# Will this change to a Trainium2 kernel pass its check?

The kernel runs 4 model parts in a row (lintf, samvit, mingru, tinystar) on the 8 cores of one Trainium2 chip. It is written with Tile and Bass and kept as a source tree under src/, which a build step joins into one file. The check builds it, runs it in the instruction-level simulator with the race detector on, and compares the outputs with a reference. The source before the change passes.

## The change

~~~diff
--- a/src/schedule.py
+++ b/src/schedule.py
@@ -80,9 +80,9 @@
         with p.section("tinystar"):
             t_query.prepare(p)
             p.stream.through("t.vn")
-            q, k, hT = t_query.stage(p)
+            q, k, v = t_query.stage(p)
             exchange.gather(p, "y2", p.gathered["y2"], t("m.y2"), None)
-            mT = t_attend.stage(p, q, k, hT)
+            mT = t_attend.stage(p, q, k, v)
             h2 = t_mlp.project(p, mT)
             h2s = exchange.gather(p, "h2s", t("t.h2s"), t("t.h2T").rearrange("p k r -> p (k r)"), h2)
             warm.spin(p, 6, 12)
--- a/src/tinystar/attend.py
+++ b/src/tinystar/attend.py
@@ -56,10 +56,10 @@
         d = p.dve.after(k).tensor_copy(t("t.mT")[64 * par : 64 * par + 64, :, :].rearrange("p j b -> p b j"), by_seq[:, :, 6 * par : 6 * par + 6])
     bank.free = d
     return d
-def stage(p, q, k, hT):
+def stage(p, q, k, v):
     groups = range(C.GROUPS)
     raw = [scores(p, g, q, k) for g in groups]
-    new = new_values(p, hT)
+    new = new_values(p, v)
     tops = [highest(p, g, raw[g]) for g in groups]
     marks = [raised(p, g, tops[g]) for g in groups]
     v = keep_values(p, new)
--- a/src/tinystar/query.py
+++ b/src/tinystar/query.py
@@ -53,18 +53,21 @@
             dst, part = t("t.qq")[lo : lo + 64, :, first : first + 6], src[lo : lo + 64, :, :].rearrange("p k r -> p r k")
             marks.append(p.act.after(s, p.zeros).copy(dst, part) if src is swapped else p.dve.after(s, p.zeros).tensor_copy(dst, part))
     p.bank[0].free = marks
-    return marks, new_key(p, hT), hT
+    return marks, new_key(p, hT), new_rows(p, hT)
 def new_key(p, hT):
     t, kb = p.t, p.bank[2]
     wk = t("t.wk").rearrange("p k a e -> p k (a e)")
     k = chain(p, kb.ap[:, 0:B], cols_by(t("t.hT"), wk, slice(0, 128)) + [bias_col(p, t("t.rows"), C.ROW_K, slice(0, 128), B)], [hT, p.doubled])
     kb.free = p.act.after(k).copy(t("t.kT")[64:128, :, 2, 64], kb.ap[64:128, 0:B])
     return kb.free
-def new_values(p, hT):
-    t, marks, vb = p.t, [], p.bank[1]
+def new_rows(p, hT):
+    t, vb = p.t, p.bank[3]
     steps = rows_by(t("t.hT"), t("t.wv"), slice(0, 64)) + [bias_row(p, t("t.rows"), C.ROW_V, slice(0, 64), B)]
     v = chain(p, vb.ap[:B, 0:64], steps, [hT, vb.free])
-    vb.free = v = p.dve.after(v).tensor_copy(t("t.vnew"), vb.ap[:B, 0:64])
+    vb.free = p.act.after(v).copy(t("t.vnew"), vb.ap[:B, 0:64])
+    return vb.free
+def new_values(p, v):
+    t, marks = p.t, []
     for bank, seqs in ((0, range(0, 8)), (1, range(8, B))):
         for b in seqs:
             lane = p.pe.after(v, p.bank[bank].free)
~~~

## Review

The change moves the value projection from attend's stage into query's stage, from bank 1 to bank 3, and its copy from DVE to ACT. What do the stage and new_values functions in query.py do before the change, and which banks are taken there?

~~~text
$ cat -n src/tinystar/query.py | sed -n '1,80p'
1	from src.common.isa import ALU, FN
2	from src.common.mm import bias_col, bias_row, chain, cols_by, rows_by
3	from src.common.norm import centred, statistics
4	from src.common.turn import bf16
5	from src.common.vectors import JOINED, REPEATED, SIX, columns
6	from src.common.warm import spin
7	from src.tinystar import config as C
8	B = C.SEQS
9	def prepare(p):
10	    t, pool = p.t, p.pool
11	    parts = [(t("t.wide"), JOINED), (t("t.wide"), SIX), (t("t.tall"), [slice(0, 128)])]
12	    p.cols_t = columns(p, t("t.cols"), parts, 7, None, p.act)
13	    pool.tensor_copy(t("t.swap")[:, 0:64], t("ident")[:, 64:128])
14	    pool.tensor_copy(t("t.swap")[:, 64:128], t("ident")[:, 0:64])
15	    pool.tensor_copy(t("t.sel"), t("t.pick"))
16	    p.act.engine.preload_act_table(FN.Exp)
17	    p.zeros = [pool.memset(t("t.qq"), 0.0), pool.memset(t("t.pr")[:, :, 1, 320:384], 0.0)]
18	def affine(p, out, src, tiles, gain, bias, mark):
19	    four = p.t("t.cols")[:, tiles : tiles + 24].rearrange("p (k v) -> p k v", v=4)
20	    column = lambda v: four[:, :, v : v + 1].to_broadcast([128, 6, B])
21	    m = p.dve.after(mark).tensor_tensor(p.t("t.hf"), src, column(gain), ALU.mult)
22	    return p.dve.after(m).tensor_tensor(out, p.t("t.hf"), column(bias), ALU.add)
23	def turned(p, xn, tiles, bank, mark):
24	    dst = bf16(p.bank[bank])[:, 0 : 6 * B]
25	    for n, s in enumerate(tiles):
26	        lane = p.pe.after(mark, p.bank[bank].free)
27	        m = (lane if n == 5 else lane.quiet).transpose(dst[:, n * B : n * B + B], xn[:, s], p.t("ident")[:B, :B])
28	    return m, dst.rearrange("p (k r) -> p k r", k=6)
29	def stage(p):
30	    t, cols = p.t, p.t("t.cols")
31	    x = t("m.y2")[:B, :]
32	    root = statistics(p, x, C.CHUNKS, t("stat"), t("mean"), t("root")[:, 0:1], C.EPS, None)
33	    xn = centred(p, t("t.xn")[:, 0:512], x, t("mean"), t("root")[:, 0:1], root)
34	    spin(p, 6, 4)
35	    m, src = turned(p, t("t.xn")[:, 0:512], REPEATED, 0, xn)
36	    hT = affine(p, t("t.hT"), src, C.TILES_A, C.GAIN_A, C.BIAS_A, [m, p.cols_t])
37	    p.bank[0].free = hT
38	    p.doubled = p.dve.tensor_copy(t("t.wk")[:, :, 1, :], t("t.wk")[:, :, 0, :])
39	    p.stream.through("t.down", after=hT)
40	    spin(p, 6, 1)
41	    q, qb = None, p.bank[1]
42	    for j in range(6):
43	        q = chain(p, qb.ap[:, j * B : j * B + B], cols_by(t("t.hT"), t("t.wq"), slice(j * 128, j * 128 + 128)), hT)
44	    out = qb.ap[:, 0 : 6 * B].rearrange("p (k r) -> p k r", k=6)
45	    bias = cols[:, C.BIAS_Q : C.BIAS_Q + 6].rearrange("p (k a) -> p k a", a=1).to_broadcast([128, 6, B])
46	    q = p.dve.after(q).tensor_tensor(t("t.hf"), out, bias, ALU.add)
47	    q = p.dve.after(q).tensor_scalar(t("t.qT"), t("t.hf"), C.SCALE, None, ALU.mult)
48	    s = chain(p, p.bank[0].ap[:, 0 : 6 * B], [(t("t.swap"), t("t.qT").rearrange("p k r -> p (k r)"))], [q, p.bank[0].free])
49	    swapped = p.bank[0].ap[:, 0 : 6 * B].rearrange("p (k r) -> p k r", k=6)
50	    marks = []
51	    for lo, even, odd in ((0, t("t.qT"), swapped), (64, swapped, t("t.qT"))):
52	        for first, src in ((0, even), (6, odd)):
53	            dst, part = t("t.qq")[lo : lo + 64, :, first : first + 6], src[lo : lo + 64, :, :].rearrange("p k r -> p r k")
54	            marks.append(p.act.after(s, p.zeros).copy(dst, part) if src is swapped else p.dve.after(s, p.zeros).tensor_copy(dst, part))
55	    p.bank[0].free = marks
56	    return marks, new_key(p, hT), hT
57	def new_key(p, hT):
58	    t, kb = p.t, p.bank[2]
59	    wk = t("t.wk").rearrange("p k a e -> p k (a e)")
60	    k = chain(p, kb.ap[:, 0:B], cols_by(t("t.hT"), wk, slice(0, 128)) + [bias_col(p, t("t.rows"), C.ROW_K, slice(0, 128), B)], [hT, p.doubled])
61	    kb.free = p.act.after(k).copy(t("t.kT")[64:128, :, 2, 64], kb.ap[64:128, 0:B])
62	    return kb.free
63	def new_values(p, hT):
64	    t, marks, vb = p.t, [], p.bank[1]
65	    steps = rows_by(t("t.hT"), t("t.wv"), slice(0, 64)) + [bias_row(p, t("t.rows"), C.ROW_V, slice(0, 64), B)]
66	    v = chain(p, vb.ap[:B, 0:64], steps, [hT, vb.free])
67	    vb.free = v = p.dve.after(v).tensor_copy(t("t.vnew"), vb.ap[:B, 0:64])
68	    for bank, seqs in ((0, range(0, 8)), (1, range(8, B))):
69	        for b in seqs:
70	            lane = p.pe.after(v, p.bank[bank].free)
71	            out = p.bank[bank].ap[64:65, (b % 8) * 64 : (b % 8) * 64 + 64]
72	            m = (lane if b == seqs[-1] else lane.quiet).matmul(out, t("ident")[:B, b : b + 1], t("t.vnew"), start=True, stop=True)
73	        marks.append((bank, seqs, m))
74	    return marks
75	def keep_values(p, marks):
76	    for bank, seqs, m in marks:
77	        src = p.bank[bank].ap[64:65, 0 : 64 * len(seqs)].rearrange("p (b e) -> p b e", e=64)
78	        dst = p.t("t.vn")[64:65, seqs[0] : seqs[-1] + 1, 5, :]
79	        p.bank[bank].free = p.act.after(m, p.stream.mark("t.vn")).copy(dst, src)
80	    return [p.bank[bank].free for bank, _, _ in marks]
~~~

src/tinystar/attend.py is the file whose stage loses the projection. Which banks, engines and waits do its scores, highest and raised functions use?

~~~text
$ cat -n src/tinystar/attend.py | sed -n '1,74p'
1	from src.common.isa import ALU, FN, X, XY
2	from src.common.turn import bf16
3	from src.tinystar import config as C
4	from src.tinystar.query import keep_values, new_values
5	from src.tinystar.residual import early
6	SIZES = (384, 321)
7	MIX = 3
8	def scores(p, g, q, k):
9	    t, pair = p.t, p.pairs[1 + g]
10	    for s in range(C.PER_GROUP):
11	        b, out = C.PER_GROUP * g + s, slice(C.PAD * s, C.PAD * s + C.PAD)
12	        for half in range(2):
13	            lo = 64 * half
14	            lane = p.pe.after(q, k, p.bank[2 + 2 * g].free, p.bank[3 + 2 * g].free)
15	            last = s == 3 and half == 1
16	            m = (lane if last else lane.quiet).matmul(pair[out, half, 0:384], t("t.qq")[lo : lo + 64, b, :], t("t.kT")[lo : lo + 64, b, :, :].rearrange("p i n -> p (i n)"), start=True, stop=True)
17	    return m
18	def highest(p, g, m):
19	    return p.dve.after(m).tensor_reduce(p.t("t.top")[:, g : g + 1], p.pairs[1 + g][:, :, 0:384], XY, ALU.max, negate=True)
20	def raised(p, g, top):
21	    t, pair = p.t, p.pairs[1 + g]
22	    for half, n in enumerate(SIZES):
23	        m = p.act.after(top, p.zeros).activation(t("t.pr")[:, g, half, 0:n], pair[:, half, 0:n], FN.Exp, bias=t("t.top")[:, g : g + 1], accum_out=t("t.tot")[:, g, half : half + 1])
24	    p.bank[2 + 2 * g].free = p.bank[3 + 2 * g].free = m
25	    return m
26	def weights(p, g, m):
27	    t, bank = p.t, p.bank[2 + 2 * g]
28	    dst = bf16(bank)[:, 0:768].rearrange("p (j r) -> p j r", j=6)
29	    for j in range(6):
30	        lane = p.pe.after(m, bank.free)
31	        a = (j // 2) * 128
32	        k = (lane if j == 5 else lane.quiet).transpose(dst[:, j, :], t("t.pr")[:, g, j % 2, a : a + 128], t("ident"))
33	    bank.free = p.dve.after(k).tensor_copy(t("t.prT")[:, g, :, :], dst)
34	    return bank.free
35	def values(p, g, m, v):
36	    t, out = p.t, p.bank[MIX].ap[:, 64 * g : 64 * g + 64]
37	    for j in range(6):
38	        n = 128 if j < 5 else 65
39	        for s in range(C.PER_GROUP):
40	            b, rows = C.PER_GROUP * g + s, slice(C.PAD * s, C.PAD * s + C.PAD)
41	            lane = p.pe.after(m, p.stream.mark("t.vn"), v if j == 5 else None, p.bank[MIX].free)
42	            last = j == 5 and s == 3
43	            r = (lane if last else lane.quiet).matmul(out[rows, :], t("t.prT")[:n, g, j, rows], t("t.vn")[:n, b, j, :], start=j == 0, stop=j == 5)
44	    return r
45	def collected(p, m, inv):
46	    t, bank = p.t, p.bank[0]
47	    src = p.bank[MIX].ap[:, 0:192].rearrange("p (g e) -> p g e", g=3)
48	    d = p.dve.after(m, inv).tensor_tensor(t("t.mix"), src, t("t.inv").rearrange("p (g a) -> p g a", a=1).to_broadcast([128, 3, 64]), ALU.mult)
49	    p.bank[MIX].free = d
50	    dst = bf16(bank)[0:64, 0:384]
51	    for g in range(C.GROUPS):
52	        lane = p.pe.after(d, bank.free)
53	        k = (lane if g == 2 else lane.quiet).transpose(dst[:, 128 * g : 128 * g + 128], t("t.mix")[:, g, :], t("ident"))
54	    by_seq = dst.rearrange("p (b r) -> p b r", r=C.PAD)
55	    for par in range(2):
56	        d = p.dve.after(k).tensor_copy(t("t.mT")[64 * par : 64 * par + 64, :, :].rearrange("p j b -> p b j"), by_seq[:, :, 6 * par : 6 * par + 6])
57	    bank.free = d
58	    return d
59	def stage(p, q, k, hT):
60	    groups = range(C.GROUPS)
61	    raw = [scores(p, g, q, k) for g in groups]
62	    new = new_values(p, hT)
63	    tops = [highest(p, g, raw[g]) for g in groups]
64	    marks = [raised(p, g, tops[g]) for g in groups]
65	    v = keep_values(p, new)
66	    by_keys = [weights(p, 0, marks[0])]
67	    for g in groups:
68	        if g < 2:
69	            by_keys.append(weights(p, g + 1, marks[g + 1]))
70	        else:
71	            early(p)
72	        m = values(p, g, by_keys[g], v)
73	    d = p.dve.after(marks[-1]).tensor_reduce(p.t("t.inv"), p.t("t.tot"), X, ALU.add)
74	    return collected(p, m, p.dve.after(d).reciprocal(p.t("t.inv"), p.t("t.inv")))
~~~

src/schedule.py gives the order of the sections. What is issued before the tinystar section?

~~~text
$ cat -n src/schedule.py | sed -n '1,80p'
1	from contextlib import ExitStack
2	from src.common import consts, exchange, outputs, slots, warm
3	from src.common.program import Program
4	from src.lintf import attend as l_attend
5	from src.lintf import loads as l_loads
6	from src.lintf import mix as l_mix
7	from src.lintf import mlp as l_mlp
8	from src.lintf import plan as l_plan
9	from src.mingru import loads as m_loads
10	from src.mingru import mlp as m_mlp
11	from src.mingru import plan as m_plan
12	from src.mingru import scan as m_scan
13	from src.mingru import windows as m_windows
14	from src.samvit import attend as s_attend
15	from src.samvit import loads as s_loads
16	from src.samvit import mlp as s_mlp
17	from src.samvit import plan as s_plan
18	from src.samvit import scores as s_scores
19	from src.tinystar import attend as t_attend
20	from src.tinystar import keys as t_keys
21	from src.tinystar import loads as t_loads
22	from src.tinystar import mlp as t_mlp
23	from src.tinystar import plan as t_plan
24	from src.tinystar import query as t_query
25	from src.tinystar import total as t_total
26	PLAN = [*consts.PLAN, *slots.PLAN, *l_plan.PLAN, *s_plan.PLAN, *m_plan.PLAN, *t_plan.PLAN]
27	def fill(p, core):
28	    first, second = s_loads.batches(p, core)
29	    m_own, m_late = m_loads.batches(p)
30	    vec, kn, vn, t_first, t_late = t_loads.batches(p, core)
31	    p.stream.add_first(first[:2] + m_own[:1] + [vec])
32	    for batches in (first[2:], second, m_own[1:], [kn], m_late, t_first, [vn], t_late):
33	        p.stream.add(batches)
34	def run(tc, ins, outs):
35	    with ExitStack() as stack, tc.manual_schedule():
36	        p = Program(tc, ins, outs, PLAN, stack)
37	        t, nc = p.t, p.nc
38	        p.stream.add(l_loads.batches(p))
39	        side = nc.vector.snap(nc.vector.partition_id() // 4)
40	        p.gathered = slots.gathered(p)
41	        with p.section("lintf"):
42	            p.stream.through("l.up0")
43	            core = nc.sync.partition_id()
44	            fill(p, core)
45	            p.stream.through("t.vec")
46	            consts.make(p)
47	            nc.gpsimd.remote_dma_hostgen_rebase()
48	            k, mine = l_attend.stage(p)
49	            states = exchange.gather(p, "states", t("l.states"), t("l.mine").rearrange("p j f -> p (j f)"), mine)
50	            p.stream.through("l.down1", after=states.here)
51	            y = l_mlp.stage(p, l_mix.stage(p, k, states))
52	            warm.spin(p, 0, 10)
53	            rows = exchange.swap(p, "rows", t("l.pair")[:, 0, :], t("l.pair")[:, 1, :], y)
54	            p.stream.through("s.far", after=rows.here)
55	        with p.section("samvit"):
56	            s_attend.prepare(p)
57	            qk, v = s_attend.stage(p, side)
58	            m_windows.prepare(p)
59	            mT = s_scores.stage(p, qk, v)
60	            heads = exchange.swap(p, "heads", t("s.other"), t("s.mT").rearrange("p j r -> p (j r)"), mT)
61	            p.stream.through("s.down1", after=heads.here)
62	            s_mlp.early(p, mT)
63	            part = s_mlp.stage(p, heads)
64	            halves = exchange.scatter(p, "halves", t("s.halves"), t("s.part"), part, "R (m S j) c -> S (R m j) c", m=4, j=4)
65	            p.stream.through("m.gate", after=halves.here)
66	        with p.section("mingru"):
67	            m_scan.prepare(p)
68	            t_keys.turn(p, range(0, 12), (4, 5, 6, 7), t_keys.double(p))
69	            piece, y1 = m_windows.stage(p, None)
70	            pieces = exchange.gather(p, "pieces", t("m.pieces"), t("m.piece").rearrange("p k r -> p (k r)"), piece)
71	            p.stream.through("m.up", after=pieces.here)
72	            warm.spin(p, 1, 18)
73	            g = m_scan.stage(p, pieces)
74	            trail = exchange.scatter(p, "trail", t("m.gT"), t("m.g"), g)
75	            p.stream.through("m.down", after=trail.here)
76	            m_mlp.early(p)
77	            warm.spin(p, 1, 12)
78	            m_mlp.stage(p, trail)
79	            exchange.to_first(p, "outs", [(p.gathered["y0"], t("l.pair")[:, 1, :]), (p.gathered["y1"], t("m.y1"))], y1)
80	        with p.section("tinystar"):
~~~

Lines 64 to 67 of query.py showed the old projection on bank 1 with a DVE copy. Hazards now: the place of t.vnew, stale free marks of banks 1 and 3, and ACT or PE order. Where does the plan place t.vnew?

~~~text
$ cat -n src/tinystar/plan.py | sed -n '1,56p'
1	from src.common.arena import pack
2	from src.common.isa import BF16, F32
3	FIRST, A, M, S = "l_attend", "t_attend", "t_mlp", "t_sum"
4	PLAN = [
5	    *pack("const", 12192, (FIRST, S), [
6	        ("t.wide", (4, 768), BF16),
7	        ("t.tall", (9, 128), BF16),
8	        ("t.cols", (128, 58), F32),
9	        ("t.rows", (4, 768), BF16),
10	        ("t.eighth", (2, 768), BF16),
11	        ("t.pick", (12, 96), F32),
12	        ("t.sel", (12, 96), BF16),
13	        ("t.swap", (128, 128), BF16),
14	    ]),
15	    *pack("w4", 0, (FIRST, A), [
16	        ("t.kn", (128, 12, 6, 64), BF16),
17	        ("t.vn", (128, 12, 6, 64), BF16),
18	        ("t.kT", (128, 12, 3, 128), BF16),
19	    ]),
20	    *pack("w1", 36864, ("s_attend", A), [
21	        ("t.wq", (128, 6, 768), BF16),
22	        ("t.wk", (128, 6, 2, 64), BF16),
23	        ("t.wv", (128, 6, 64), BF16),
24	    ]),
25	    *pack("w2", 20480, ("m_scan", S), [
26	        ("t.wo", (128, 6, 768), BF16),
27	        ("t.up", (128, 6, 384), BF16),
28	        ("t.down", (128, 3, 768), BF16),
29	    ]),
30	    *pack("act", 2048, (A, S), [
31	        ("t.xn", (12, 768), BF16),
32	        ("t.hT", (128, 6, 12), BF16),
33	        ("t.hf", (128, 6, 12), F32),
34	        ("t.qT", (128, 6, 12), BF16),
35	        ("t.qq", (128, 12, 32), BF16),
36	        ("t.yT", (128, 6, 12), BF16),
37	        ("t.vnew", (12, 64), BF16),
38	        ("t.top", (128, 3), F32),
39	        ("t.tot", (128, 3, 2), F32),
40	        ("t.inv", (128, 3), F32),
41	        ("t.mix", (128, 3, 64), BF16),
42	        ("t.mT", (128, 6, 12), BF16),
43	        ("t.h2T", (128, 6, 12), BF16),
44	        ("t.x1", (12, 768), BF16),
45	        ("t.hid", (128, 3, 96), BF16),
46	    ]),
47	    *pack("w2", 0, (A, S), [
48	        ("t.pr", (128, 3, 2, 384), BF16),
49	        ("t.prT", (128, 3, 6, 128), BF16),
50	    ]),
51	    *pack("w2", 9216, (M, S), [
52	        ("t.part", (96, 768), BF16),
53	        ("t.y", (96, 96), BF16),
54	        ("t.sum", (96, 96), F32),
55	    ]),
56	]
~~~

Line 37 of plan.py placed t.vnew in the act region from t_attend to t_sum. How does src/common/arena.py place tiles?

~~~text
$ cat -n src/common/arena.py | sed -n '1,51p'
1	from concourse import mybir
2	from src.common.isa import BF16, F32
3	STAGES = ("l_attend", "l_mlp", "s_attend", "s_mlp", "m_scan", "m_gates", "m_mlp", "t_attend", "t_mlp", "t_sum")
4	SIZES = {
5	    "const": 18176,
6	    "w1": 49152,
7	    "w2": 61440,
8	    "w3": 11264,
9	    "w4": 27648,
10	    "recv": 17408,
11	    "act": 22528,
12	}
13	START = {}
14	for _name, _size in SIZES.items():
15	    START[_name] = sum(SIZES[k] for k in START)
16	TOTAL = sum(SIZES.values())
17	WIDTH = {BF16: 2, F32: 4}
18	def pack(region, start, span, items):
19	    out, at = [], start
20	    for name, shape, dtype in items:
21	        free = WIDTH[dtype]
22	        for n in shape[1:]:
23	            free *= n
24	        out.append((name, START[region] + at, free, shape, dtype, (STAGES.index(span[0]), STAGES.index(span[1]))))
25	        at += (free + 31) // 32 * 32
26	    assert at <= SIZES[region], f"{region}: {at} bytes packed, {SIZES[region]} in the region"
27	    return out
28	def check(plan):
29	    assert len({p[0] for p in plan}) == len(plan), "two tensors of one name"
30	    for i, (a, at, n, _, _, span) in enumerate(plan):
31	        for b, bt, m, _, _, other in plan[:i]:
32	            if at < bt + m and bt < at + n and span[0] <= other[1] and other[0] <= span[1]:
33	                raise AssertionError(f"{a} and {b} share bytes in one stage")
34	class Arena:
35	    def __init__(self, tc, plan, stack):
36	        check(plan)
37	        nc = self.nc = tc.nc
38	        base = (nc.sbuf_base + 63) // 64 * 64
39	        pad = base - nc.sbuf_base
40	        stack.enter_context(nc.sbuf_tensor("arena", [128, TOTAL + pad], mybir.dt.uint8))
41	        self.plan = {p[0]: p for p in plan}
42	        self.base, self.placed = base, {}
43	        self.pairs = [stack.enter_context(nc.psum_tensor(f"pair{i}", [128, 2, 512], F32)) for i in range(4)]
44	    def ap(self, name):
45	        if name not in self.placed:
46	            _, at, _, shape, dtype, _ = self.plan[name]
47	            self.placed[name] = self.nc.alloc_sbuf_tensor_at(name, list(shape), dtype, offset=self.base + at)
48	        t = self.placed[name]
49	        return t[tuple(slice(None) for _ in shape_of(t))]
50	def shape_of(t):
51	    return t.shape
~~~

Lines 8 to 25 of attend.py showed scores waiting for the free marks of banks 2 and 3, and raised replacing them. How does src/common/program.py define the banks, the pairs and their free marks?

~~~text
$ cat -n src/common/program.py | sed -n '1,50p'
1	from contextlib import contextmanager
2	from src.common.arena import Arena
3	from src.common.lanes import EPOCH, Lane
4	from src.common.stream import Stream
5	class Bank:
6	    def __init__(self, ap):
7	        self.ap, self.free = ap, None
8	class Program:
9	    def __init__(self, tc, ins, outs, plan, stack):
10	        self.tc, self.nc = tc, tc.nc
11	        nc = tc.nc
12	        self.ins = {k: v[tuple(slice(None) for _ in v.shape)] for k, v in ins.items()}
13	        self.outs = [v[:, :] for v in outs]
14	        engines = dict(pe=nc.tensor, act=nc.scalar, dve=nc.vector, pool=nc.gpsimd)
15	        self.lanes = {k: Lane(k, e, tc.alloc_semaphore("lane_" + k)) for k, e in engines.items()}
16	        self.pe, self.act, self.dve, self.pool = (self.lanes[k] for k in engines)
17	        self.arena = Arena(tc, plan, stack)
18	        self.pairs = self.arena.pairs
19	        self.bank = [Bank(self.pairs[i // 2][:, i % 2, :]) for i in range(8)]
20	        self.stream = Stream(self)
21	        self.entered = False
22	    def t(self, name):
23	        return self.arena.ap(name)
24	    @contextmanager
25	    def section(self, name):
26	        done = {}
27	        EPOCH[0] += 1
28	        with self.tc.tile_critical(name=name, done=done):
29	            for lane in self.lanes.values():
30	                lane.begin()
31	            for bank in self.bank:
32	                bank.free = None
33	            self.stream.begin()
34	            self.finished, self.foreign = {}, []
35	            yield
36	            self.stream.finish(done)
37	            for sem, count, ap in self.foreign:
38	                done.setdefault((sem, count), []).append(whole(ap))
39	            for lane in self.lanes.values():
40	                assert lane.covered, f"{name}: the last instructions of {lane.name} raise nothing"
41	                if lane.count:
42	                    late = [whole(a) for n, a in lane.touched.items() if n not in self.finished]
43	                    done.setdefault((lane.sem, lane.count), []).extend(late)
44	            for tensor, mark in self.finished.values():
45	                done.setdefault((mark.sem, mark.count), []).append(tensor)
46	    def finish(self, ap, mark):
47	        self.finished[ap.tensor.name] = (whole(ap), mark)
48	def whole(ap):
49	    t = ap.tensor
50	    return t[tuple(slice(None) for _ in t.shape)]
~~~

Still open is what a call of after on an engine waits for. How does src/common/lanes.py turn marks into waits, and what does quiet leave out?

~~~text
$ cat -n src/common/lanes.py | sed -n '1,38p'
1	EPOCH = [0]
2	class Mark:
3	    def __init__(self, sem, count):
4	        self.sem, self.count, self.epoch = sem, count, EPOCH[0]
5	class Quiet:
6	    def __init__(self, lane):
7	        self.lane = lane
8	    def __getattr__(self, op):
9	        return lambda *args, **how: self.lane.issue(op, False, args, how)
10	class Lane:
11	    def __init__(self, name, engine, sem):
12	        self.name, self.engine, self.sem = name, engine, sem
13	        self.quiet = Quiet(self)
14	        self.begin()
15	    def begin(self):
16	        self.count, self.covered, self.seen, self.touched = 0, True, {}, {}
17	    def after(self, *marks):
18	        for m in marks:
19	            if isinstance(m, (list, tuple)):
20	                self.after(*m)
21	            elif m is not None and m.epoch == EPOCH[0] and self.seen.get(id(m.sem), 0) < m.count:
22	                self.engine.wait_ge(m.sem, m.count)
23	                self.seen[id(m.sem)] = m.count
24	        return self
25	    def issue(self, op, marked, args, how):
26	        for a in (*args, *how.values()):
27	            tensor = getattr(a, "tensor", None)
28	            if tensor is not None and tensor.name not in self.touched:
29	                self.touched[tensor.name] = a
30	        inst = getattr(self.engine, op)(*args, **how)
31	        self.covered = marked
32	        if not marked:
33	            return None
34	        inst.then_inc(self.sem, 1)
35	        self.count += 1
36	        return Mark(self.sem, self.count)
37	    def __getattr__(self, op):
38	        return lambda *args, **how: self.issue(op, True, args, how)
~~~

Lines 65 and 66 of query.py showed the projection built from rows_by, bias_row and chain. How does src/common/mm.py build these, and what do they wait for?

~~~text
$ cat -n src/common/mm.py | sed -n '1,16p'
1	def chain(p, out, steps, ready=None, part=None):
2	    for i, (a, b, *marks) in enumerate(steps):
3	        last = i == len(steps) - 1
4	        lane = p.pe.after(ready, marks)
5	        m = (lane if last else lane.quiet).matmul(out, a, b, start=part != "next" and i == 0, stop=last, skip_group_check=part is not None)
6	    return m
7	def rows_by(xT, w, cols):
8	    return [(xT[:, k, :], w[:, k, cols]) for k in range(xT.shape[1])]
9	def cols_by(xT, w, cols):
10	    return [(w[:, k, cols], xT[:, k, :]) for k in range(xT.shape[1])]
11	def bias_row(p, stack, i, cols, rows):
12	    n = i + 1
13	    return (p.t("ident")[:n, i : i + 1].to_broadcast([n, rows]), stack[:n, cols])
14	def bias_col(p, stack, i, cols, rows):
15	    n = i + 1
16	    return (stack[:n, cols], p.t("ident")[:n, i : i + 1].to_broadcast([n, rows]))
~~~

Mm.py lines 1 to 6 wait for the marks handed in. t.vnew stands in the act region, apart from its neighbours by pack's running offset. Which tiles of src/mingru/plan.py lie under t.vnew's bytes in the act region, and until which stage?

~~~text
$ cat -n src/mingru/plan.py | sed -n '1,48p'
1	from src.common.arena import pack
2	from src.common.isa import BF16, F32
3	FIRST, A, G, M, T = "l_attend", "m_scan", "m_gates", "m_mlp", "t_attend"
4	PLAN = [
5	    *pack("const", 8608, (FIRST, M), [
6	        ("m.vec", (2, 128), BF16),
7	        ("m.cols", (128, 3), F32),
8	        ("m.rows", (1, 512), BF16),
9	        ("m.ga", (64, 512), BF16),
10	        ("m.gm", (40, 512), BF16),
11	        ("m.fold", (128, 64), BF16),
12	        ("m.order", (64, 40), BF16),
13	    ]),
14	    *pack("w3", 0, (FIRST, M), [
15	        ("m.wy", (128, 4, 128), BF16),
16	        ("m.wu", (128, 4, 128), BF16),
17	        ("m.wf", (128, 4, 128), BF16),
18	        ("m.wo", (128, 8, 512), BF16),
19	    ]),
20	    *pack("w1", 0, ("s_attend", M), [
21	        ("m.gate", (128, 4, 1536), BF16),
22	        ("m.up", (128, 4, 1536), BF16),
23	        ("m.down", (128, 12, 512), BF16),
24	    ]),
25	    *pack("act", 0, (A, T), [("m.y1", (64, 768), BF16)]),
26	    *pack("act", 2048, (A, M), [
27	        ("m.total", (64, 2), F32),
28	        ("m.junk", (64, 512), BF16),
29	        ("m.xn", (64, 512), BF16),
30	        ("m.piece", (128, 4, 48), BF16),
31	    ]),
32	    *pack("act", 5120, (A, M), [
33	        ("m.th", (128, 320), F32),
34	        ("m.keep", (128, 320), F32),
35	        ("m.feed", (128, 320), F32),
36	        ("m.trail", (128, 320), F32),
37	        ("m.side", (128, 320), F32),
38	        ("m.g", (128, 8, 40), BF16),
39	    ]),
40	    *pack("act", 12288, (A, T), [
41	        ("m.xn2", (40, 512), BF16),
42	        ("m.h2T", (128, 4, 40), BF16),
43	        ("m.sg", (128, 12, 40), F32),
44	        ("m.hid", (128, 12, 40), BF16),
45	        ("m.y2", (40, 512), BF16),
46	        ("m.yT", (128, 2, 4, 40), BF16),
47	    ]),
48	]
~~~

Mingru/plan.py lines 32 and 33 put m.th at act offset 5120, where t.vnew also falls (2048+1536+160+288+160+768+160). How does src/mingru/scan.py use m.th, an earlier owner of t.vnew's bytes, and on which engines?

~~~text
$ cat -n src/mingru/scan.py | sed -n '1,27p'
1	from src.common.isa import ALU, FN
2	from src.common.mm import chain
3	from src.common.vectors import columns
4	from src.mingru import config as C
5	def prepare(p):
6	    t = p.t
7	    p.act.engine.preload_act_table(FN.Silu)
8	    m = columns(p, t("m.cols")[:, 0:2], [(t("m.vec"), [slice(0, 128)])], 7, None, p.act)
9	    p.pool.after(m).tensor_scalar(t("m.cols")[:, 2:3], t("m.cols")[:, 1:2], C.SHIFT, 0.5, ALU.add, ALU.mult)
10	def stage(p, pieces):
11	    t, cols = p.t, p.t("m.cols")
12	    f, u, y = (p.bank[b].ap[:, 0 : C.LENGTH] for b in (4, 5, 6))
13	    x = t("m.pieces").rearrange("p r (k m j) -> p k m r j", k=4, j=4)
14	    over = lambda w: [(w[:, k, :], x[:, k, 0:10, :, :]) for k in range(4)]
15	    mf, mu, my = chain(p, f, over(t("m.wf")), [pieces.there, p.stream.mark("m.wf", "m.wu", "m.wy"), [p.bank[b].free for b in (4, 5, 6)]]), chain(p, u, over(t("m.wu"))), chain(p, y, over(t("m.wy")))
16	    th, keep, feed, trail, side = (t("m." + n) for n in ("th", "keep", "feed", "trail", "side"))
17	    a = p.act.after(mf).activation(th, f, FN.Tanh, bias=cols[:, 2:3], scale=0.5)
18	    k = p.dve.after(a).tensor_scalar(keep, th, 0.5, 0.5, ALU.mult, ALU.add)
19	    b = p.pool.after(a).tensor_scalar(feed, th, -0.5, 0.5, ALU.mult, ALU.add)
20	    d = p.dve.after(mu, b).scalar_tensor_tensor(feed, u, cols[:, 0:1], feed, ALU.add, ALU.mult)
21	    s = p.act.after(my).activation(side, y, FN.Silu)
22	    d = p.dve.after(k, d).tensor_tensor_scan(trail, keep, feed, 0.0, ALU.mult, ALU.add)
23	    split = lambda x, first, n: x[:, first : first + 8 * n].rearrange("p (m s j) -> p s m j", s=8, j=4)
24	    for c, (dst, first, n) in enumerate(((slice(0, C.CRIT), 8 * C.REST, C.CRIT), (slice(C.CRIT, C.ROWS), 0, C.REST))):
25	        out = t("m.g")[:, :, dst].rearrange("p s (m j) -> p s m j", j=4)
26	        m = p.dve.after(d, s).tensor_tensor(out, split(trail, first, n), split(side, first, n), ALU.mult)
27	    return m
~~~

scan.py lines 17 to 22 use m.th on ACT, DVE and Pool. Lines 24 to 45 of program.py wrap each section in tile_critical with a done table, and lines 31 and 32 clear bank marks. What do the docs say of done and section entry?

~~~text
$ grep -rnE 'tile_critical|done=' docs
(library or docs, not printed)
~~~

The grep pointed to docs/trainium-docs/programming-models/02-tile.md, lines 147 to 160, for done; line 149 says that with it part of the order is Tile's work and part the kernel's. Within one section, which accesses does Tile order, and how do accesses to tiles of earlier sections wait?

~~~text
$ cat -n docs/trainium-docs/programming-models/02-tile.md | sed -n '116,166p'
(library or docs, not printed)
~~~

By line 118 of 02-tile.md, the waits between the instructions of a section's body do not come from Tile. By lines 153 and 154, with done= it holds a body instruction until earlier work on its tensors is over, and at the section's edges it also orders two tensors that alloc_sbuf_tensor_at gave common bytes and separate names (handles built by hand and repeats of one name excepted). Does the changed kernel pass the check?

## Verdict

1. The change moves the value projection ahead of scores, from bank 1 to bank 3, and its copy into t.vnew from DVE to ACT.
2. Bank 3: scores for g=0 writes pair 1, banks 2 and 3. attend.py line 14 waits for both free marks, so PE waits for the ACT copy of new_rows before overwriting.
3. Bank 1 weighs most: its free mark is now None when new_values writes it (program.py line 32 clears it). Its last reader is the DVE add at query.py line 46. Line 47 waits for that add, and the chain at line 48 makes PE wait for line 47, so later PE writes are ordered.
4. t.vnew: the PE matmuls wait for v, now the ACT mark. schedule.py and attend.py both pass v.
5. t.vnew lies at act offset 5120, where m.th lay. scan.py reads m.th on DVE and Pool; DVE waits for Pool at line 20. The ACT copy waits for PE, which waits for hT on DVE. The alias rule above covers the section's edge.
6. Queues: the chain of new_rows is handed hT and bank 3's free mark, still None there, ACT waits for the finished chain, and neither needs scores, so no cycle arises. The operands and bias row are unchanged.

Forecast: passes.

## The check

~~~text
tile_stack_lintf_samvit_mingru_tinystar.py: 46 modules, 1539 lines
Relative error of output 0 in the simulator: 2.730e-03
Relative error of output 1 in the simulator: 4.127e-03
Relative error of output 2 in the simulator: 5.179e-03
Relative error of output 3 in the simulator: 6.166e-03
1 passed
~~~

## What the pass rests on

The changed kernel passed, with the largest printed relative error 6.166e-03 on output 3. The pass did not show which order carried it. With bank 3's free mark no longer set by new_rows while v still reaches new_values, does the race detector report the scores write against the ACT copy?

The free mark of bank 3, set by new_rows, guards the ACT copy from bank 3 to t.vnew against scores for g=0. At attend.py line 14 PE waits for q, k and the free marks of banks 2 and 3; of these, bank 3's mark alone covers the t.vnew copy, since k marks the earlier ACT copy to t.kT. Without it, the half=1 matmul for s=0 writes rows 0 to 31, columns 0 to 383 of bank 3 while ACT may still read rows 0 to 11, columns 0 to 63. The kernel should fail with a data race.

~~~diff
--- a/src/tinystar/query.py
+++ b/src/tinystar/query.py
@@ -64,8 +64,7 @@
     t, vb = p.t, p.bank[3]
     steps = rows_by(t("t.hT"), t("t.wv"), slice(0, 64)) + [bias_row(p, t("t.rows"), C.ROW_V, slice(0, 64), B)]
     v = chain(p, vb.ap[:B, 0:64], steps, [hT, vb.free])
-    vb.free = p.act.after(v).copy(t("t.vnew"), vb.ap[:B, 0:64])
-    return vb.free
+    return p.act.after(v).copy(t("t.vnew"), vb.ap[:B, 0:64])
 def new_values(p, v):
     t, marks = p.t, []
     for bank, seqs in ((0, range(0, 8)), (1, range(8, B))):
~~~

The build should succeed and the run should stop with a RaceCondition in the tinystar section, on pair1's bank 3, between a PE matmul write from scores and the ACT copy that reads the value projection.

~~~text
tile_stack_lintf_samvit_mingru_tinystar.py: 46 modules, 1538 lines
E   concourse.bass_interp.WorkerRaceCondition: Worker process crashed during simulation: 1 (exit code 1), 2 (exit code 1), 3 (exit code 1), 4 (exit code 1), 5 (exit code 1), 6 (exit code 1), 7 (exit code 1), 8 (exit code 1)
E   Worker 1 raised bass_rust.PsumBankConflict: PSUM bank conflict (core 0): PE WRITE(pair1) and the earlier Activation READ(pair1) both use PSUM bank 3, partitions 0-31, and nothing orders them: the earlier instruction is Activation instruction #91 and engine PE is only synchronized with Activation instructions through #90. Two engines may not access one 2048-byte PSUM bank within the same 32-partition quadrant at the same time, reads included and whether or not their bytes overlap (here partitions 0-11 on Activation and 0-31 on PE): the bank is one single-ported RAM per partition and the hardware does not arbitrate. On trn2 the NEFF runs to completion and NRT reports TRAINIUM_NC_ERROR_TYPE_PSUM_COLLISION (NRT_EXEC_COMPLETED_WITH_ERR, code 1004), a colliding read can return corrupted data and a colliding Activation or DVE write is mostly dropped; measured for every pairing of a PE write, an Activation read or write and a DVE read or write in one block, clean across quadrants and across banks. Order the two with a semaphore wait, or put them on different banks. (neuron-cc's scheduler
E   Prior Instruction I-3109 : ACT TensorCopy wait:S[lane_pe]>=128 out=[dt.bfloat16@timed_kernel/t.vnew_3108_set:[[64, 12], [1, 64]]] in=[dt.float32@pair1_set+512:[[1024, 12], [1, 64]]]  update:S[lane_act]++1 layer=timed_kernel
E   Current Instruction I-3117 :  PE Matmult out=[dt.float32@pair1_set+512:[[1024, 32], [1, 384]]] in=[dt.bfloat16@timed_kernel/t.kT_1841_set+294912:[[4608, 64], [1, 384]], dt.bfloat16@timed_kernel/t.qq_2994_set+24576:[[384, 64], [1, 32]]] start_tensor_calc=True stop_tensor_calc=True tile_size=(64, 32) tile_position=(64, 0)  layer=timed_kernel
E   Prior READ AP: PhysicalAccessPattern(ap=[[1024, 12], [1, 64]], offset=512, dtype=dt.float32, dynamic_ap_info=None, memref='pair1', memsetref='pair1_set', shape_register=None, bass_ap=None)
E   Current WRITE AP: PhysicalAccessPattern(ap=[[1024, 32], [1, 384]], offset=512, dtype=dt.float32, dynamic_ap_info=None, memref='pair1', memsetref='pair1_set', shape_register=None, bass_ap=None)
E   Prior Instruction Traceback:
E     File "test_sim_stack_lintf_samvit_mingru_tinystar.py", line 1161, in test_tile_stack_lintf_samvit_mingru_tinystar
E       _rtest()
E     File "test_sim_stack_lintf_samvit_mingru_tinystar.py", line 867, in test_tile_stack_lintf_samvit_mingru_tinystar
E       _ret = tile_stack_lintf_samvit_mingru_tinystar_kernel(tc, ins, outs)
E     File "src/main.py:16, in tile_stack_lintf_samvit_mingru_tinystar_kernel
E       schedule__run(tc, ins, outs)
E     File "src/schedule.py:83, in schedule__run
E       q, k, v = tinystar_query__stage(p)
E     File "src/tinystar/query.py:56, in tinystar_query__stage
E       return marks, tinystar_query__new_key(p, hT), tinystar_query__new_rows(p, hT)
E     File "src/tinystar/query.py:67, in tinystar_query__new_rows
E       return p.act.after(v).copy(t("t.vnew"), vb.ap[:tinystar_query__B, 0:64])
E     File "src/common/lanes.py:38, in <lambda>
E       return lambda *args, **how: self.issue(op, True, args, how)
E     File "src/common/lanes.py:30, in issue
E       inst = getattr(self.engine, op)(*args, **how)
E   Current Instruction Traceback:
E     File "test_sim_stack_lintf_samvit_mingru_tinystar.py", line 1161, in test_tile_stack_lintf_samvit_mingru_tinystar
E       _rtest()
E     File "test_sim_stack_lintf_samvit_mingru_tinystar.py", line 867, in test_tile_stack_lintf_samvit_mingru_tinystar
E       _ret = tile_stack_lintf_samvit_mingru_tinystar_kernel(tc, ins, outs)
E     File "src/main.py:16, in tile_stack_lintf_samvit_mingru_tinystar_kernel
E       schedule__run(tc, ins, outs)
E     File "src/schedule.py:85, in schedule__run
E       mT = tinystar_attend__stage(p, q, k, v)
E     File "src/tinystar/attend.py:61, in tinystar_attend__stage
E       raw = [tinystar_attend__scores(p, g, q, k) for g in groups]
E     File "src/tinystar/attend.py:16, in tinystar_attend__scores
E       m = (lane if last else lane.quiet).matmul(pair[out, half, 0:384], t("t.qq")[lo : lo + 64, b, :], t("t.kT")[lo : lo + 64, b, :, :].rearrange("p i n -> p (i n)"), start=True, stop=True)
E     File "src/common/lanes.py:9, in <lambda>
E       return lambda *args, **how: self.lane.issue(op, False, args, how)
E     File "src/common/lanes.py:30, in issue
E       inst = getattr(self.engine, op)(*args, **how)
E   (The other workers' errors are in this exception's `raised`, and on stderr.)
1 failed
~~~

## Why

In src/tinystar/query.py, new_rows projects the values into bank 3 and stores the lane_act mark of its ACT copy to t.vnew in that bank's free field. In src/tinystar/attend.py, scores for g=0 makes PE wait for that mark before its matmuls overwrite bank 3. The changed kernel passed. With only that assignment removed, worker 1 raised PsumBankConflict on bank 3: the ACT read was Activation instruction #91, while PE was synchronized with Activation only through #90. The runs do not isolate the orders on bank 1 or on t.vnew.

In these runs, PE's reuse of the value projection's bank held where PE waited for the mark of the copy out of it, and failed where that wait was gone.

Read before the verdict: src/tinystar/query.py:1-80, src/tinystar/attend.py:1-74, src/schedule.py:1-80, src/tinystar/plan.py:1-56, src/common/arena.py:1-51, src/common/program.py:1-50, src/common/lanes.py:1-38, src/common/mm.py:1-16, src/mingru/plan.py:1-48, src/mingru/scan.py:1-27, docs/trainium-docs/programming-models/02-tile.md:116-166.
